# Will this change to a Trainium2 kernel pass its check?

The kernel runs 3 model parts in a row (starcoder3, gmlpb, pe) on the 8 cores of one Trainium2 chip. It is written with Tile and Bass and kept as a source tree under src/, which a build step joins into one file. The check builds it, runs it in the instruction-level simulator with the race detector on, and compares the outputs with a reference. The source before the change passes.

## The change

~~~diff
--- a/src/gmlpb/layer.py
+++ b/src/gmlpb/layer.py
@@ -68,5 +68,5 @@
         rows.collect(k, 0, "gm_x")
         block(k, 1, lambda: k.mem["gm_x"][:], meet, lambda: k.rest.send(meet, range(1, 3)))
         pe_layer.early_loads(k, "repeated", "gm_zr11")
-    return low
+    low.write()
 
--- a/src/pe/attend.py
+++ b/src/pe/attend.py
@@ -20,11 +20,11 @@
         bank=bank,
         last=head == HEADS - 1,
     )
-def run(k):
+def run(k, extra):
     m = k.mem
     weights, turned = Ring([f"pe_p{i}" for i in range(3)]), Ring([f"pe_pT{i}" for i in range(3)])
     att, banks = Attention(k, Ring(BANKS["scores"]), weights, turned, Ring(BANKS["turned"])), Ring(BANKS["beside"])
-    parts, scaled = Parts(k, banks), []
+    parts, scaled, work = Parts(k, banks), [], extra
     def project(t, j, mixed):
         cols = slice(512 * j, 512 * j + 512)
         pairs = [(m["pe_mix"][:, P * t : P * t + P], m["pe_wo"][:, 0, cols])]
@@ -33,7 +33,10 @@
         if i == 2:
             scaled.append(scale(k, 0))
         t, one = divmod(i - HEADS - 2, HEADS)
-        others = [lambda mixed: idle(k, (5, 4, 3)[min(i, 2)], banks)]
+        if i > HEADS * TILES + 2 - len(work):
+            others = [lambda mixed, one=work[i - HEADS * TILES - 3]: one(banks)]
+        else:
+            others = [lambda mixed: idle(k, (5, 4, 3)[min(i, 2)], banks)]
         return ([lambda mixed: project(t, one, mixed)] if 0 <= t < TILES else []) + others
     def mixed_out(t):
         return m["pe_mix"][:, P * t : P * t + P], k.bank(OUT)[:, 0:P]
--- a/src/pe/layer.py
+++ b/src/pe/layer.py
@@ -18,7 +18,7 @@
     k.stream.hold([behind])
     k.stream.send(what[name]())
 def late_loads(k):
-    k.stream.hold(["pe_h1"])
+    k.stream.hold(["sc_high_recv4"])
     k.stream.send([loads.weights(k, "down"), loads.weights(k, "up")])
 def send_parts(k, meet, pieces):
     for t, j in pieces:
@@ -26,7 +26,7 @@
 def gather(k, meet, name):
     for half in range(2):
         meet.gather_turned(k.mem[f"{name}{half}"][:], k.mem[f"{name}_own{half}"])
-def run(k, before):
+def run(k):
     m = k.mem
     y1 = Output(k, "y1", lambda t: m["gm_y"][16 * t : 16 * t + 16, :], 512, k.outs[1][:, :], range(4))
     quarters = [m[f"pe_out{q}"] for q in range(WIDTH // QUARTER)]
@@ -48,17 +48,15 @@
         k.rest.send(meet, range(3, 4))
         y1.send(meet)
         k.rest.fill("pe_h")
+        k.rest.send(meet, range(4, 5))
         late_loads(k)
         k.rest.sums(5)
-        for one in (*before, y1):
-            one.write()
+        high[0].send(meet)
+        y1.write()
         qkv.run(k)
         table(k, ACT.Exp)
-        k.rest.send(meet, range(4, 5))
-        high[0].send(meet)
-        attend.run(k)
+        attend.run(k, k.rest.pieces(5))
         send_parts(k, meet, [(t, j) for t in range(TILES) for j in range(COLS)])
-        k.rest.sums(5)
         late = [f"pe_recv{TILES - 1}{COLS - 1}"]
         k.sends.hold(late)
         for one in high[1:3]:
@@ -66,7 +64,7 @@
         k.stream.hold(late)
         for one in high[:2]:
             one.write()
-        warm(k, 10, "pe_parts")
+        warm(k, 8, "pe_parts")
         with section(k, "pe_mid"):
             sums, turns, spare = Ring([0, 1]), Ring([2, 3]), Ring([4])
             owned.collect_attention(k, sums)
@@ -80,7 +78,6 @@
         meet.phase_over()
         with section(k, "pe_scale"):
             owned.scale(k, 1)
-        k.sends.hold(["pe_h21"])
         for one in high[3:]:
             one.send(meet)
         owned.base(k, 1, lambda cols: m["pe_x4"][:, cols])
--- a/src/schedule.py
+++ b/src/schedule.py
@@ -25,6 +25,6 @@
     layer.queries(k)
     layer.attention(k)
     layer.mlp(k)
-    low = gm_layer.run(k)
-    pe_layer.run(k, [low])
+    gm_layer.run(k)
+    pe_layer.run(k)
 
--- a/src/starcoder3/down.py
+++ b/src/starcoder3/down.py
@@ -28,13 +28,17 @@
         k.pe.matmul(psum, picker(k, TILES - 1, ROWS), m[f"sc_low_recv{TILES - 1}"][:], start=True, stop=False)
         k.DVE.wait(k.PE.mark(k.pe.matmul(psum, w, m["sc_x1B"][:, 0:512], start=False, stop=True)))
         k.DVE.mark(k.dve.tensor_copy(m["sc_y0_last"][first:ROWS, :], psum[first:ROWS, :]))
-def high_rows(k, chunk, j, banks):
+def high_rows(k, chunk, j, banks, by_act=False):
     m, rows, cols, bank = k.mem, chunk.rows, slice(512 * j, 512 * j + 512), banks.take(k.PE)
     x1 = m[f"sc_x1{chunk.name}"]
     received = [m[f"sc_high_recv{t}"][:, 512 * (j - 1) : 512 * j] for t in chunk.tiles]
-    psum, summed = add_parts(k, bank, received, rows, [])
-    k.DVE.wait(summed)
-    point = k.DVE.mark(k.dve.tensor_tensor(x1[:, cols], psum, x1[:, cols], OP.add))
+    psum, summed = add_parts(k, bank, received, rows, [(m["ident"][0:rows, 0:rows], x1[:, cols])] if by_act else [])
+    if by_act:
+        k.ACT.wait(summed)
+        point = k.ACT.mark(k.act.copy(x1[:, cols], psum))
+    else:
+        k.DVE.wait(summed)
+        point = k.DVE.mark(k.dve.tensor_tensor(x1[:, cols], psum, x1[:, cols], OP.add))
     banks.free(point)
     return point
 assert COLS == 6
--- a/src/starcoder3/rest.py
+++ b/src/starcoder3/rest.py
@@ -36,6 +36,11 @@
                 down.high_rows(k, (A, B)[i // PIECES], 1 + i % PIECES, banks)
             banks.over(k)
         self.summed = steps.stop
+    def pieces(self, n):
+        steps = range(self.summed, self.summed + n)
+        self.summed = steps.stop
+        args = [((A, B)[i // PIECES], 1 + i % PIECES) for i in steps]
+        return [lambda banks, one=one: down.high_rows(self.k, *one, banks, by_act=True) for one in args]
     def output(self, tiles):
         k = self.k
         chunk = A if tiles.start < B.first else B
~~~

## Review

The diff changes src/pe/attend.py so that run takes extra pieces and puts them in place of idle steps. This look opens that file: how many steps does the loop run, which index does each piece get, and which ring of banks is handed to it?

~~~text
$ cat -n src/pe/attend.py | sed -n '1,60p'
1	from src.common.arena import BANKS
2	from src.common.attention import Attention, Tile
3	from src.common.order import Ring
4	from src.common.parts import Parts
5	from src.common.setup import idle
6	from src.common.weave import run as run_woven
7	from src.common.weave import weave
8	from src.pe.config import COLS, DIM, HEADS, P, TILES, TOKENS
9	from src.pe.owned import scale
10	OUT = BANKS["mixed"]
11	def query_tile(k, t, head):
12	    m, dims, bank = k.mem, slice(DIM * head, DIM * head + DIM), OUT
13	    return Tile(
14	        query=lambda: m["pe_q"][dims, P * t : P * t + P],
15	        keys=lambda: m["pe_k"][dims, :],
16	        masks=[],
17	        value=lambda j: m["pe_v"][:, j, dims],
18	        n=TILES,
19	        out=lambda: k.bank(bank)[dims, 0:P],
20	        bank=bank,
21	        last=head == HEADS - 1,
22	    )
23	def run(k):
24	    m = k.mem
25	    weights, turned = Ring([f"pe_p{i}" for i in range(3)]), Ring([f"pe_pT{i}" for i in range(3)])
26	    att, banks = Attention(k, Ring(BANKS["scores"]), weights, turned, Ring(BANKS["turned"])), Ring(BANKS["beside"])
27	    parts, scaled = Parts(k, banks), []
28	    def project(t, j, mixed):
29	        cols = slice(512 * j, 512 * j + 512)
30	        pairs = [(m["pe_mix"][:, P * t : P * t + P], m["pe_wo"][:, 0, cols])]
31	        parts.group(f"pe_part{t}{j}", m[f"pe_part{t}{j}"][:], pairs, [[mixed[t], scaled]])
32	    def pieces(i):
33	        if i == 2:
34	            scaled.append(scale(k, 0))
35	        t, one = divmod(i - HEADS - 2, HEADS)
36	        others = [lambda mixed: idle(k, (5, 4, 3)[min(i, 2)], banks)]
37	        return ([lambda mixed: project(t, one, mixed)] if 0 <= t < TILES else []) + others
38	    def mixed_out(t):
39	        return m["pe_mix"][:, P * t : P * t + P], k.bank(OUT)[:, 0:P]
40	    def everything():
41	        steps = [query_tile(k, t, head) for t in range(TILES) for head in range(HEADS)]
42	        mixed = yield from weave(k, att, steps, HEADS, mixed_out, pieces)
43	        for i in range(len(steps) + 2, HEADS * (TILES + 1) + 2):
44	            for piece in pieces(i):
45	                piece(mixed)
46	        yield
47	    run_woven(k, "pe_att", att, banks, HEADS * TILES + 3, everything(), "pe_mix")
48	    assert COLS == HEADS and TOKENS == P * TILES
~~~

Line 43 of src/pe/attend.py runs the tail up to step HEADS * (TILES + 1) + 1, and the new index is i - HEADS * TILES - 3, which reaches zero at step HEADS * TILES + 3; the ring is BANKS["beside"]. The sizes were not shown. This look at src/pe/config.py, imported on line 8, asks: what are HEADS, TILES and COLS?

~~~text
$ cat -n src/pe/config.py | sed -n '1,30p'
1	P = 128
2	TOKENS, WIDTH, HIDDEN, CORES = 384, 1024, 4096, 8
3	KT, TILES = WIDTH // P, TOKENS // P
4	HALF = KT // 2
5	ROWS = 16 * TILES
6	HEADS, DIM = 2, 64
7	SCALE = 0.125
8	UP_BLOCKS = HIDDEN // CORES // P
9	COLS = WIDTH // 512
10	QUARTER = WIDTH // 4
~~~

HEADS is 2, TILES 3 and COLS 2, so the tail loop takes i = 8 and 9. With five pieces the condition is i > 3 and the index i - 9: steps 4 to 9 would give -5 to -1, then 0. This look at src/common/weave.py, imported on line 6, asks: which values of i does weave pass, and is each returned piece executed?

~~~text
$ cat -n src/common/weave.py | sed -n '1,50p'
1	from src.common.order import section
2	def weave(k, att, steps, heads, mixed_out, pieces, act_turns=lambda i: i % 3 == 2):
3	    mixed, n = {}, len(steps)
4	    for i in range(n + 2):
5	        work = list(pieces(i))
6	        for following in ([steps[0]] if i == 0 else []) + steps[i + 1 : i + 2]:
7	            att.begin(following)
8	        if i < n:
9	            att.middle(steps[i])
10	        for piece in work[: len(work) // 2]:
11	            piece(mixed)
12	        if 0 < i <= n:
13	            att.turn(steps[i - 1], act_turns(i))
14	        for piece in work[len(work) // 2 :]:
15	            piece(mixed)
16	        if i > 1:
17	            before = steps[i - 2]
18	            done = att.product(before)
19	            if before.last:
20	                u = (i - 2) // heads
21	                out, psum = mixed_out(u)
22	                k.ACT.wait(done)
23	                mixed[u] = att.out_credit[before.bank] = k.ACT.mark(k.act.copy(out, psum))
24	        yield i
25	    return mixed
26	def run(k, name, att, banks, iterations, it, mix, before=None, after=None):
27	    with section(k, name):
28	        if before:
29	            before()
30	        for _ in range(iterations):
31	            next(it)
32	        att.over(mix)
33	        banks.over(k)
34	        if after:
35	            after()
~~~

weave passes i = 0 to 7 and executes each piece (lines 10 to 15); run advances the iterator nine times, so the tail executes i = 8 and 9, and piece 0 appears at steps 4 and 9. This look follows the rest.py hunk: which chunk and columns is piece 0, and when are the received tiles released or x1 consumed?

~~~text
$ cat -n src/starcoder3/rest.py | sed -n '1,75p'
1	from src.common.arena import BANKS
2	from src.common.order import Ring, section
3	from src.common.parts import Parts
4	from src.common.root import Output
5	from src.starcoder3 import down
6	from src.starcoder3.config import A, B, COLS, TILES
7	PIECES = COLS - 1
8	ORDER = [(1, 1), *((0, j) for j in range(1, COLS)), *((1, j) for j in range(2, COLS))]
9	ORDER += [(t, j) for t in B.tiles for j in range(1, COLS)]
10	class Rest:
11	    def __init__(self, k, gaps):
12	        self.k, self.gaps, self.made, self.sent, self.summed, self.turn = k, gaps, 0, 0, 0, 0
13	    def fill(self, gap):
14	        k, groups = self.k, range(self.made, min(self.made + self.gaps[gap], PIECES * TILES))
15	        if not groups:
16	            return
17	        self.turn += 1
18	        with section(k, f"sc_rest{self.turn}"):
19	            parts = Parts(k, Ring(BANKS["rest"]), ("act",))
20	            for g in groups:
21	                down.group(k, parts, *ORDER[g])
22	            parts.banks.over(k)
23	        self.made = groups.stop
24	    def buffers(self, tiles):
25	        return [self.k.mem[f"sc_high_recv{t}"][:] for t in tiles]
26	    def send(self, meet, tiles):
27	        assert not any(t in tiles for t, _ in ORDER[self.made :])
28	        down.send(self.k, meet, "high", tiles)
29	        self.sent = tiles.stop
30	    def sums(self, n):
31	        k, steps = self.k, range(self.summed, self.summed + n)
32	        assert self.sent >= (A.n if steps.stop <= PIECES else TILES)
33	        with section(k, f"sc_sums{self.summed}"):
34	            banks = Ring(BANKS["rest"])
35	            for i in steps:
36	                down.high_rows(k, (A, B)[i // PIECES], 1 + i % PIECES, banks)
37	            banks.over(k)
38	        self.summed = steps.stop
39	    def output(self, tiles):
40	        k = self.k
41	        chunk = A if tiles.start < B.first else B
42	        def rows(t):
43	            first = 16 * (t - chunk.first)
44	            return k.mem[f"sc_x1{chunk.name}"][first : first + 16, 512:]
45	        out = k.outs[0][128 * tiles.start : 128 * tiles.stop, 512:]
46	        return Output(k, f"y0_high{tiles.start}", rows, 512 * PIECES, out, tiles)
~~~

With PIECES = COLS - 1 and src/starcoder3/down.py asserting COLS == 6, five summed steps make chunk A, and pieces 5 to 9 chunk B, columns 1 to 5. Release was not shown there. This look follows the hunks of src/pe/layer.py: in which order stand the sends, held streams and loads that now wait on sc_high_recv4?

~~~text
$ cat -n src/pe/layer.py | sed -n '1,80p'
1	from src.common.exchange import meeting
2	from src.common.kern import ACT
3	from src.common.order import Ring, section
4	from src.common.parts import Parts
5	from src.common.root import LastOutput, Output
6	from src.common.setup import idle, table, warm
7	from src.gmlpb import rows
8	from src.pe import attend, enter, loads, mlp, owned, qkv
9	from src.pe.config import COLS, QUARTER, TILES, WIDTH
10	def early_loads(k, name, behind):
11	    repeated = [("pe_scales", ("ls_a", "ls_m")), ("pe_bias", ("b_o", "b_down"))]
12	    what = {
13	        "tables": lambda: [loads.tables(k)],
14	        "qkv": lambda: [loads.w_qkv(k)],
15	        "o": lambda: [loads.weights(k, "o")],
16	        "repeated": lambda: [loads.repeated(k, *one) for one in repeated],
17	    }
18	    k.stream.hold([behind])
19	    k.stream.send(what[name]())
20	def late_loads(k):
21	    k.stream.hold(["pe_h1"])
22	    k.stream.send([loads.weights(k, "down"), loads.weights(k, "up")])
23	def send_parts(k, meet, pieces):
24	    for t, j in pieces:
25	        meet.scatter_rows((k.mem[f"pe_recv{t}{j}"][:], k.mem[f"pe_part{t}{j}"][:]))
26	def gather(k, meet, name):
27	    for half in range(2):
28	        meet.gather_turned(k.mem[f"{name}{half}"][:], k.mem[f"{name}_own{half}"])
29	def run(k, before):
30	    m = k.mem
31	    y1 = Output(k, "y1", lambda t: m["gm_y"][16 * t : 16 * t + 16, :], 512, k.outs[1][:, :], range(4))
32	    quarters = [m[f"pe_out{q}"] for q in range(WIDTH // QUARTER)]
33	    y2 = LastOutput(k, quarters, lambda t, cols: m[f"pe_y{cols.start // QUARTER}"][16 * t : 16 * t + 16, :], k.outs[2], range(TILES))
34	    recv = [m[f"pe_recv{t}{j}"][:] for t in range(TILES) for j in range(COLS)]
35	    high = [k.rest.output(range(t, t + 1)) for t in range(5)]
36	    roots = [one.all[:] for one in (y1, *high)] + [one[:] for one in quarters]
37	    outs = [m[f"pe_h{i}"][:] for i in range(2)] + recv + [m[f"pe_h2{i}"][:] for i in range(2)] + roots
38	    outs += k.rest.buffers(range(3, 5))
39	    n = len(outs) + len(quarters)
40	    rows.collect(k, 1, "gm_y")
41	    with meeting(k, outs, n=n, phases=2, roots=len(roots)) as meet:
42	        k.rest.fill("pe_norm")
43	        enter.stats(k)
44	        enter.norm(k)
45	        gather(k, meet, "pe_h")
46	        owned.base(k, 0, lambda cols: m["gm_y"][0:48, :])
47	        k.sends.hold(["pe_h1"])
48	        k.rest.send(meet, range(3, 4))
49	        y1.send(meet)
50	        k.rest.fill("pe_h")
51	        late_loads(k)
52	        k.rest.sums(5)
53	        for one in (*before, y1):
54	            one.write()
55	        qkv.run(k)
56	        table(k, ACT.Exp)
57	        k.rest.send(meet, range(4, 5))
58	        high[0].send(meet)
59	        attend.run(k)
60	        send_parts(k, meet, [(t, j) for t in range(TILES) for j in range(COLS)])
61	        k.rest.sums(5)
62	        late = [f"pe_recv{TILES - 1}{COLS - 1}"]
63	        k.sends.hold(late)
64	        for one in high[1:3]:
65	            one.send(meet)
66	        k.stream.hold(late)
67	        for one in high[:2]:
68	            one.write()
69	        warm(k, 10, "pe_parts")
70	        with section(k, "pe_mid"):
71	            sums, turns, spare = Ring([0, 1]), Ring([2, 3]), Ring([4])
72	            owned.collect_attention(k, sums)
73	            idle(k, 8, spare)
74	            owned.norm(k, turns)
75	            sums.over(k)
76	            turns.over(k)
77	            spare.over(k)
78	        table(k, ACT.Gelu_apprx_tanh)
79	        gather(k, meet, "pe_h2")
80	        meet.phase_over()
~~~

src/pe/layer.py lines 48 to 61 show the old order: the tile 4 send stood after qkv.run and the last five sums after send_parts; the change moves both and holds late_loads on sc_high_recv4. The release was not shown. This look follows hold from line 21: where are hold, gather_turned, scatter_rows and the arrival counts defined?

~~~text
$ grep -rnE 'def (hold|send|write|gather_turned|scatter_rows|phase_over|meeting|high_rows|output|stream|early_loads|over|free|take|idle)\b|sc_high_recv|\.hold\(|class ' src
src/starcoder3/down.py:13:def send(k, meet, which, tiles):
src/starcoder3/down.py:31:def high_rows(k, chunk, j, banks):
src/starcoder3/down.py:34:    received = [m[f"sc_high_recv{t}"][:, 512 * (j - 1) : 512 * j] for t in chunk.tiles]
src/starcoder3/config.py:12:class Chunk:
src/starcoder3/layer.py:41:    k.stream.hold([f"sc_h1B{PIECES - 1}"])
src/starcoder3/layer.py:57:        k.stream.hold(["sc_recv1"])
src/starcoder3/layer.py:75:        k.stream.hold([f"sc_h2A{PIECES - 1}"])
src/starcoder3/layer.py:80:        k.stream.hold([f"sc_recv{TILES - 1}"])
src/starcoder3/layer.py:91:    k.stream.hold(["sc_h2B0"])
src/starcoder3/kv.py:31:def send(k, meet):
src/starcoder3/q.py:15:class Queries:
src/starcoder3/q.py:51:    def over(self):
src/starcoder3/plan.py:34:        at(f"sc_high_recv{t}", [128, 512 * (COLS - 1)], BF16, RD + 5120 * t, ("gm_0" if t < 2 else "gm_1" if t == 2 else "pe_in", "end"))
src/starcoder3/rest.py:10:class Rest:
src/starcoder3/rest.py:25:        return [self.k.mem[f"sc_high_recv{t}"][:] for t in tiles]
src/starcoder3/rest.py:26:    def send(self, meet, tiles):
src/starcoder3/rest.py:39:    def output(self, tiles):
src/starcoder3/attend.py:28:class Woven:
src/starcoder3/attend.py:60:def send(k, meet, t, pieces=range(COLS)):
src/starcoder3/ln1.py:44:def send(k, meet, chunk):
src/pe/layer.py:10:def early_loads(k, name, behind):
src/pe/layer.py:18:    k.stream.hold([behind])
src/pe/layer.py:21:    k.stream.hold(["pe_h1"])
src/pe/layer.py:47:        k.sends.hold(["pe_h1"])
src/pe/layer.py:63:        k.sends.hold(late)
src/pe/layer.py:66:        k.stream.hold(late)
src/pe/layer.py:83:        k.sends.hold(["pe_h21"])
src/pe/layer.py:88:        k.stream.hold(["pe_h21"])
src/common/parts.py:1:class Parts:
src/common/kern.py:9:class Engine:
src/common/kern.py:20:class Kern:
src/common/kern.py:41:    def over(self, points, *names):
src/common/arena.py:19:class Placed:
src/common/arena.py:25:class Arena:
src/common/stream.py:1:class Stream:
src/common/stream.py:6:    def hold(self, names):
src/common/stream.py:13:    def send(self, loads, **how):
src/common/order.py:2:class Line:
src/common/order.py:18:class Ring:
src/common/order.py:21:    def take(self, writer):
(65 lines in all)
~~~

Line 34 of src/starcoder3/plan.py gives sc_high_recv3 and sc_high_recv4 to the end, so the moved sums do not lose them to a later tile; hold is in src/common/stream.py. What a held stream waits for was not shown. This look asks: does hold wait for arrival or for reading, on which engine does it stall, and does it stall later entries?

~~~text
$ cat -n src/common/stream.py | sed -n '1,60p'
1	class Stream:
2	    def __init__(self, k, name, engine, depth):
3	        self.k, self.name, self.engine, self.turn = k, name, engine, 0
4	        self.held = k.tc.alloc_semaphore(f"{name}_held")
5	        self.ring = [k.tc.alloc_semaphore(f"{name}{i}") for i in range(depth)]
6	    def hold(self, names):
7	        done = {}
8	        with self.k.tc.tile_critical(name=f"{self.name}_hold{self.turn}", done=done):
9	            tensors = [self.k.mem[x][:] for x in names]
10	            self.engine.keepalive_nop([self.engine.lower_ap(x) for x in tensors])
11	            self.engine.nop().then_inc(self.held, 1)
12	            done[(self.held, 1)] = tensors
13	    def send(self, loads, **how):
14	        assert len(loads) <= len(self.ring)
15	        done = {}
16	        with self.k.tc.tile_critical(name=f"{self.name}_{self.turn}", done=done):
17	            for name, dmas, *sources in loads:
18	                sem = self.ring[self.turn % len(self.ring)]
19	                self.turn += 1
20	                for out, in_ in dmas:
21	                    self.engine.dma_start(out=out, in_=in_, **how).then_inc(sem, 16)
22	                done[(sem, 16 * len(dmas))] = [self.k.mem[x][:] for x in (name, *sources)]
~~~

The placement line of sc_high_recv4 came from src/starcoder3/plan.py, line 34. The life of sc_x1B and the tiles near it were not shown by it. This look reads that file around line 34: until which mark do sc_x1A and sc_x1B live, and which tile lies on the same bytes during the moved sums?

~~~text
$ cat -n src/starcoder3/plan.py | sed -n '1,75p'
1	from src.common.kern import BF16, F32
2	from src.starcoder3.config import A, B, CHUNKS, COLS, HEADS, KT, P, PIECE, PIECES, ROWS, TILES, TOKENS, UP_BLOCKS, WIDTH
3	SLOT = 6144
4	RA, RB, RC, RD, RE, RF, S = 0, 31232, 61952, 92672, 129536, 147968, 166400
5	def place(k, s):
6	    at = k.mem.place
7	    weights(at)
8	    first_norm(at)
9	    for i, c in enumerate(CHUNKS):
10	        at(f"sc_x1{c.name}", [c.rows, WIDTH], BF16, s + 6144 * i, ("start", "end"))
11	    s += 12288
12	    at("sc_bias_kv", [4, P], BF16, s, ("start", "sc_kv"))
13	    places = {"bias0": s, "att": s + 4096, "mix": s + 16640, "h2own": s + 20480, "end": s + 24320}
14	    attention(at, places)
15	    for g in range(PIECES):
16	        at(f"sc_h2A_own{g}", [128, PIECE, A.rows], BF16, places["bias0"] + 2048 + 384 * g, ("sc_collectA", "sc_upA"))
17	        own = (places["h2own"] + 2560, places["end"] + 3200)[g // 2] + 576 * (g % 2)
18	        at(f"sc_h2B_own{g}", [128, PIECE, B.rows], BF16, own, ("sc_collectA", "sc_upA"))
19	        at(f"sc_h2A{g}", [128, 8, PIECE, A.rows], BF16, RA + 3200 * g, ("sc_collectA", "sc_upA"))
20	        at(f"sc_h2B{g}", [128, 8, PIECE, B.rows], BF16, RA + 12800 + 4608 * g, ("sc_collectA", "sc_upB"))
21	        at(f"sc_n2A{g}", [A.rows, P * PIECE], BF16, RB + 1536 * g, ("sc_collectA", "sc_collectA"))
22	        at(f"sc_n2B{g}", [B.rows, P * PIECE], BF16, RB + SLOT + 1536 * g, ("sc_collectA", "sc_upA"))
23	    at("sc_temp2", [128, PIECE * B.rows], F32, places["att"] + 11392, ("sc_collectA", "sc_upA"))
24	    for b in range(UP_BLOCKS):
25	        at(f"sc_hidA{b}", [128, 256], BF16, places["att"] + 512 * b, ("sc_upA", "gm_1"))
26	        at(f"sc_hidB{b}", [128, 384], BF16, places["att"] + 3072 + 768 * b, ("sc_upA", "pe_in"))
27	    for t in range(TILES):
28	        part = ("sc_collectA" if t == 4 else "sc_att", "sc_att" if t < 2 else "sc_collectA")
29	        at(f"sc_part{t}", [128, WIDTH], BF16, RB + SLOT * t, part)
30	        at(f"sc_recv{t}", [128, WIDTH], BF16, RC + SLOT * t, ("sc_att", "sc_collectA"))
31	        at(f"sc_low_part{t}", [128, 512], BF16, RB + SLOT * t, ("sc_upB", "gm_0"))
32	        at(f"sc_low_recv{t}", [128, 512], BF16, RC + SLOT * t, ("sc_upA", "gm_0"))
33	        at(f"sc_high_part{t}", [128, 512 * (COLS - 1)], BF16, RB + SLOT * t + 1024, ("sc_upB" if t == 1 else "gm_0", "gm_1" if t < 3 else "pe_in"))
34	        at(f"sc_high_recv{t}", [128, 512 * (COLS - 1)], BF16, RD + 5120 * t, ("gm_0" if t < 2 else "gm_1" if t == 2 else "pe_in", "end"))
35	    at("sc_affine", [128, 4, KT], F32, places["end"] + 2560, ("start", "sc_upA"))
36	    at("vec_rows1", [128, 128], BF16, places["end"] + 2944, ("start", "sc_upA"))
37	    at("sc_affine_raw", [4 * PIECES, P * PIECE], BF16, RC + 4 * SLOT + 1280, ("start", "sc_ln1"))
38	    at("sc_y0", [16 * (TILES - 1), 512], BF16, places["end"], ("gm_0", "end"))
39	    at("sc_y0_last", [ROWS, 512], BF16, places["mix"] + 2560, ("gm_0", "gm_1"))
40	    return places
41	def weights(at):
42	    for g in range(4):
43	        at(f"sc_wk{g}", [128, 6, 256], BF16, RB + SLOT * g, ("start", "sc_kv"))
44	        at(f"sc_wv{g}", [128, 6, 256], BF16, RB + SLOT * g + 3072, ("start", "sc_kv"))
45	        at(f"sc_wq{g}", [128, 6, 384], BF16, RE + 4608 * g, ("start", "sc_q"))
46	        at(f"sc_wup{g}", [128, 6, 768], BF16, RD + 9216 * g, ("start", "sc_upB"))
47	    for h in range(HEADS):
48	        at(f"sc_wo{h}", [128, WIDTH], BF16, RF + SLOT * h, ("start", "sc_collectA"))
49	    for j in range(COLS):
50	        base, first = (RE, "sc_att") if j < 3 else (RF, "sc_upA")
51	        at(f"sc_wd{j}", [128, UP_BLOCKS, 512], BF16, base + SLOT * (j % 3), (first, "gm_1"))
52	def first_norm(at):
53	    at("sc_x_0", [ROWS, WIDTH // 2], BF16, RC, ("start", "sc_ln1"))
54	    at("sc_x_1", [ROWS, WIDTH // 2], BF16, RB + 4 * SLOT, ("start", "sc_ln1"))
55	    at("sc_temp1", [128, PIECE * B.rows], F32, RC + 4 * SLOT + 3072, ("start", "sc_ln1"))
56	    at("sc_n", [ROWS, WIDTH], BF16, RC + SLOT, ("start", "sc_ln1"))
57	    own = RC + 2 * SLOT
58	    for g in range(PIECES):
59	        at(f"sc_h1A_own{g}", [128, PIECE, A.rows], BF16, own + 384 * g, ("start", "sc_kv"))
60	        at(f"sc_h1B_own{g}", [128, PIECE, B.rows], BF16, own + 1536 + 576 * g, ("start", "sc_kv"))
61	        at(f"sc_h1A{g}", [128, 8, PIECE, A.rows], BF16, RA + 3200 * g, ("start", "sc_q"))
62	        at(f"sc_h1B{g}", [128, 8, PIECE, B.rows], BF16, RA + 12800 + 4608 * g, ("start", "sc_att"))
63	    at("sc_v_own", [128, 2, ROWS], BF16, RC + 2 * SLOT + 3840, ("start", "sc_kv"))
64	    at("sc_k_dup", [128, 8, ROWS], BF16, RC + 2 * SLOT + 4352, ("start", "sc_kv"))
65	    at("sc_v_dup", [ROWS, 8, 128], BF16, RC + 3 * SLOT, ("start", "sc_kv"))
66	    at("sc_rot_raw", [128, 2, TILES, 64], BF16, RC + 3 * SLOT + 2048, ("start", "sc_ln1"))
67	    at("vec_rows0", [128, 128], BF16, RC + 3 * SLOT + 4608, ("start", "sc_q"))
68	def attention(at, places):
69	    s = places["att"]
70	    at("sc_q", [128, HEADS, TOKENS], BF16, s, ("sc_q", "sc_att"))
71	    at("sc_kT", [128, TOKENS], BF16, s + 3840, ("sc_q", "sc_att"))
72	    at("sc_v", [128, TILES, 128], BF16, s + 5120, ("sc_kv", "sc_att"))
73	    for i in range(3):
74	        at(f"sc_p{i}", [128, 512], BF16, s + 6400 + 1024 * i, ("sc_att", "sc_att"))
75	        at(f"sc_pT{i}", [128, 512], BF16, s + 9472 + 1024 * i, ("sc_att", "sc_att"))
~~~

hold makes a keep-alive access to the tiles it names, in a section of its own; sc_x1A and sc_x1B live from start to end (plan.py lines 9 and 10), so their bytes stay their own. The new ACT copy of sc_x1B now lies in the pe_att section. This look at src/common/order.py, imported by weave.py, asks: what do section, take, free and over order at the end?

~~~text
$ cat -n src/common/order.py | sed -n '1,70p'
1	from contextlib import contextmanager
2	class Line:
3	    def __init__(self, k, engine, name):
4	        self.k, self.engine, self.count = k, engine, 0
5	        self.sem = k.tc.alloc_semaphore(name)
6	    def mark(self, instruction):
7	        instruction.then_inc(self.sem, 1)
8	        self.count += 1
9	        return self, self.count, self.k.section_id
10	    def wait(self, *points):
11	        for point in points:
12	            if isinstance(point, list):
13	                self.wait(*point)
14	            elif point and point[2] == self.k.section_id:
15	                self.engine.wait_ge(point[0].sem, point[1])
16	    def wait_own(self):
17	        self.engine.wait_ge(self.sem, self.count)
18	class Ring:
19	    def __init__(self, buffers):
20	        self.buffers, self.credit, self.turn, self.at = list(buffers), [None] * len(buffers), 0, 0
21	    def take(self, writer):
22	        self.at = self.turn % len(self.buffers)
23	        self.turn += 1
24	        writer.wait(self.credit[self.at])
25	        return self.buffers[self.at]
26	    def free(self, points, at=None):
27	        self.credit[self.at if at is None else at] = points
28	    def over(self, k):
29	        for name, points in zip(self.buffers, self.credit):
30	            if points:
31	                k.over(points, name)
32	@contextmanager
33	def section(k, name):
34	    k.section_id += 1
35	    for line in k.lines:
36	        line.count = 0
37	    k.touched, k.listed, k.users, done = {}, {}, {}, {}
38	    with k.tc.tile_critical(name=name, done=done):
39	        yield
40	        unnamed = set(k.users) - {tensor[:].tensor.name for tensor in k.touched.values()}
41	        assert not unnamed, f"{unnamed} not named in the section: Tile would wait for everything"
42	        for name, tensor in k.touched.items():
43	            points = k.listed.get(name) or k.ends(tensor)
44	            for point in points:
45	                done.setdefault((point[0].sem, point[1]), []).append(tensor[:])
46	        for line in k.lines:
47	            if line.count:
48	                done.setdefault((line.sem, line.count), [])
49	    k.touched = k.listed = None
~~~

section closes each touched tensor with its engine points, so the ACT copy of sc_x1B is published; take waits on the bank's last point. This look gathers, from the hunks that drop the pe_h21 hold and move low, the placed lines: when do the y0_high roots, pe_out, pe_x4, ident and down or up weights live, which banks form beside, and where is low written?

~~~text
$ grep -rnE 'y0_high|y0_low|"(beside|rest|mixed|scores|turned)":|BANKS =|at\(.*"(ident|pe_wdown|pe_wup|pe_down|pe_up|pe_w[a-z]*)|at\(f?"(ident|pe_w|pe_down|pe_up|pe_x4|pe_part|pe_recv|pe_out|y[0-9])|low( =|\.)|def (add_parts|write|send|group|collect_attention)|phase_over|mem\["ident"\]|place\("?f?"?(ident|y0|y1)' src
src/starcoder3/down.py:5:def group(k, parts, t, j):
src/starcoder3/down.py:13:def send(k, meet, which, tiles):
src/starcoder3/layer.py:54:        meet.phase_over()
src/starcoder3/layer.py:79:        meet.phase_over()
src/starcoder3/kv.py:31:def send(k, meet):
src/starcoder3/rest.py:26:    def send(self, meet, tiles):
src/starcoder3/rest.py:46:        return Output(k, f"y0_high{tiles.start}", rows, 512 * PIECES, out, tiles)
src/starcoder3/attend.py:60:def send(k, meet, t, pieces=range(COLS)):
src/starcoder3/ln1.py:37:        view, turned = flip(k, 5, [raw[:, j, :] for j in range(PIECE)], k.mem["ident"][:], 4 * PIECES)
src/starcoder3/ln1.py:44:def send(k, meet, chunk):
src/pe/owned.py:29:def collect_attention(k, banks):
src/pe/layer.py:23:def send_parts(k, meet, pieces):
src/pe/layer.py:80:        meet.phase_over()
src/pe/plan.py:6:    at("pe_wqkv", [128, KT, 384], BF16, RC, ("gm_1", "pe_in"))
src/pe/plan.py:7:    at("pe_wo", [128, 1, WIDTH], BF16, RC + 2 * SLOT, ("gm_1", "pe_att"))
src/pe/plan.py:8:    at("pe_wup", [128, KT, 512], BF16, RE + 8192, ("pe_in", "pe_mlp"))
src/pe/plan.py:9:    at("pe_wdown", [128, UP_BLOCKS, WIDTH], BF16, RF, ("pe_in", "pe_mlp"))
src/pe/plan.py:35:            at(f"pe_part{t}{j}", [128, 512], BF16, RA + 12800 + 2048 * t + 1024 * j, ("pe_att", "pe_mlp"))
src/pe/plan.py:36:            at(f"pe_recv{t}{j}", [128, 512], BF16, RA + 18944 + 2048 * t + 1024 * j, ("pe_in", "pe_mlp"))
src/pe/plan.py:37:    at("pe_x4", [ROWS, WIDTH], F32, RA + 25088, ("pe_in", "pe_mlp"))
src/pe/plan.py:42:        at(f"pe_out{q}", [128, TILES, QUARTER], BF16, RB + SLOT + 1536 * q, ("pe_in", "end"))
src/schedule.py:28:    low = gm_layer.run(k)
src/common/flip.py:24:    view, turned = flip(k, bank, [block(b) for b in blocks], k.mem["ident"][:], rows)
src/common/parts.py:9:    def group(self, name, out, pairs, ready=None):
src/common/arena.py:5:BANKS = {
src/common/arena.py:6:    "scores": (0, 1),
src/common/arena.py:7:    "turned": (2, 3),
src/common/arena.py:8:    "mixed": 4,
src/common/arena.py:9:    "beside": (5, 6, 7),
src/common/arena.py:17:    "rest": (6, 7),
src/common/stream.py:13:    def send(self, loads, **how):
src/common/setup.py:22:        consts.identity(k, k.mem["ident"][:])
src/common/setup.py:51:        moving = k.mem["ident"][:, 0:1].to_broadcast([128, 512])
src/common/setup.py:52:        last = k.pe.matmul(k.bank(bank), k.mem["ident"][:], moving, start=True, stop=True)
src/common/root.py:6:    def send(self, meet):
src/common/root.py:9:    def write(self):
src/common/root.py:15:    def send(self, meet, i):
src/common/root.py:20:    def write(self, i):
src/common/collect.py:5:def add_parts(k, bank, received, rows, extra, between=lambda i: None):
src/common/attention.py:21:            last = k.pe.matmul(cols, k.mem["ident"][:], k.mem[mask][:], start=False, stop=i == len(tile.masks) - 1)
(48 lines in all)
~~~

BANKS["beside"] is 5, 6, 7, so the step 9 project takes the bank freed by the ACT copy of step 7: a second read of sc_x1B is ordered after the step 4 ACT copy. The weights, pe_x4 and pe_out were placed; the y0_high roots and low's write were not shown. This look at src/pe/plan.py asks: who shares bytes with the loads and the roots?

~~~text
$ cat -n src/pe/plan.py | sed -n '1,60p'
1	from src.common.kern import BF16, F32
2	from src.pe.config import COLS, HALF, KT, QUARTER, ROWS, TILES, TOKENS, UP_BLOCKS, WIDTH
3	from src.starcoder3.plan import RA, RB, RC, RD, RE, RF, SLOT
4	def place(k, places):
5	    at, s = k.mem.place, places["att"]
6	    at("pe_wqkv", [128, KT, 384], BF16, RC, ("gm_1", "pe_in"))
7	    at("pe_wo", [128, 1, WIDTH], BF16, RC + 2 * SLOT, ("gm_1", "pe_att"))
8	    at("pe_wup", [128, KT, 512], BF16, RE + 8192, ("pe_in", "pe_mlp"))
9	    at("pe_wdown", [128, UP_BLOCKS, WIDTH], BF16, RF, ("pe_in", "pe_mlp"))
10	    at("pe_scales", [128, 2, WIDTH], BF16, RC + 3 * SLOT + 1024, ("pe_in", "pe_mlp"))
11	    at("pe_bias", [ROWS, 2, WIDTH], BF16, RC + SLOT + 1024, ("pe_in", "pe_mlp"))
12	    at("pe_rot_raw", [128, 2, TILES, 32], BF16, RC + 2 * SLOT + 4096, ("gm_1", "pe_in"))
13	    at("pe_rot_wide", [128, 2, TILES, 128], BF16, RC + 2 * SLOT + 4480, ("gm_1", "pe_in"))
14	    at("pe_cos", [128, TOKENS], BF16, RC + 4 * SLOT, ("gm_1", "pe_in"))
15	    at("pe_sin", [128, TOKENS], BF16, RC + 4 * SLOT + 1024, ("gm_1", "pe_in"))
16	    at("pe_n", [ROWS, 512], BF16, places["h2own"], ("pe_in", "pe_in"))
17	    for i in range(2):
18	        at(f"pe_h_own{i}", [128, HALF, ROWS], BF16, places["h2own"] + 1024 + 384 * i, ("pe_in", "pe_in"))
19	        at(f"pe_h2_own{i}", [128, HALF, ROWS], BF16, places["h2own"] + 1792 + 384 * i, ("pe_mid", "pe_mid"))
20	        at(f"pe_h{i}", [128, 8, HALF, ROWS], BF16, RA + 3072 * i, ("pe_in", "pe_in"))
21	        at(f"pe_h2{i}", [128, 8, HALF, ROWS], BF16, RA + 6144 + 3072 * i, ("pe_in", "pe_mlp"))
22	    at("pe_q", [128, TOKENS], BF16, s, ("pe_in", "pe_att"))
23	    at("pe_k", [128, TOKENS], BF16, s + 768, ("pe_in", "pe_att"))
24	    at("pe_v", [128, TILES, 128], BF16, s + 1536, ("pe_in", "pe_att"))
25	    for i in range(3):
26	        at(f"pe_raw{i}", [128, TOKENS], BF16, s + 7680 + 768 * i, ("pe_in", "pe_in"))
27	        at(f"pe_p{i}", [128, TOKENS], BF16, s + 7680 + 768 * i, ("pe_att", "pe_att"))
28	        at(f"pe_pT{i}", [128, TOKENS], BF16, s + 9984 + 768 * i, ("pe_att", "pe_att"))
29	    for i in range(4):
30	        turn = s + 9984 + 768 * i if i < 3 else places["mix"] + 768
31	        at(f"pe_turn{i}", [128, TOKENS], BF16, turn, ("pe_in", "pe_in"))
32	    at("pe_mix", [128, TOKENS], BF16, places["mix"], ("pe_att", "pe_att"))
33	    for t in range(TILES):
34	        for j in range(COLS):
35	            at(f"pe_part{t}{j}", [128, 512], BF16, RA + 12800 + 2048 * t + 1024 * j, ("pe_att", "pe_mlp"))
36	            at(f"pe_recv{t}{j}", [128, 512], BF16, RA + 18944 + 2048 * t + 1024 * j, ("pe_in", "pe_mlp"))
37	    at("pe_x4", [ROWS, WIDTH], F32, RA + 25088, ("pe_in", "pe_mlp"))
38	    at("pe_n2", [ROWS, WIDTH], BF16, RD + 29696, ("pe_mid", "pe_mid"))
39	    at("pe_hid", [128, UP_BLOCKS, TOKENS], BF16, places["mix"] + 768, ("pe_mlp", "pe_mlp"))
40	    for q in range(WIDTH // QUARTER):
41	        at(f"pe_y{q}", [ROWS, QUARTER], BF16, RD + 31744 + 512 * q, ("pe_mlp", "end"))
42	        at(f"pe_out{q}", [128, TILES, QUARTER], BF16, RB + SLOT + 1536 * q, ("pe_in", "end"))
43	    assert COLS == 2
~~~

plan.py gives pe_wup and pe_wdown bytes from pe_in to pe_mlp, pe_x4 RA + 25088; it does not show the y0_high roots. Those roots, the write of low and the dropped pe_h21 hold stay open. The decisive repeat rests on add_parts, listed at src/common/collect.py line 5: does it add the extra pair and each received part into one psum?

~~~text
$ cat -n src/common/collect.py | sed -n '1,40p'
1	def picker(k, t, rows):
2	    return k.mem["pick"][:, 128 - 16 * t : 128 - 16 * t + rows]
3	def shifted(k, count, shift, rows):
4	    return k.mem["wide"][0:count, 128 - shift : 128 - shift + rows]
5	def add_parts(k, bank, received, rows, extra, between=lambda i: None):
6	    psum = k.bank(bank)[0:rows, 0 : received[0].shape[-1]]
7	    pairs = [(picker(k, t, rows), part) for t, part in enumerate(received)] + extra
8	    for i, (w, m) in enumerate(pairs):
9	        between(i)
10	        last = k.pe.matmul(psum, w, m, start=i == 0, stop=i == len(pairs) - 1)
11	    return psum, k.PE.mark(last)
~~~

add_parts in src/common/collect.py lines 5 to 11 adds every received part and the identity pair into one psum, so a second run of a piece adds its parts again. The y0_high roots, the write of low and the dropped pe_h21 hold remain open. Does the run report the doubled values or another fault first?

## Verdict

1. The change runs five sums (chunk B, columns 1 to 5, rest.py lines 30 to 38) as attention pieces, copied by ACT. It also moves the tile 4 send, holds late_loads on sc_high_recv4, moves low.write() and drops the pe_h21 hold.
2. Before, sums(5) ran each step once, after send_parts (pe/layer.py line 61).
3. Now HEADS = 2 and TILES = 3, so work is used when i > 3, with index i - 9. weave passes 0 to 7; attend.py line 43 adds 8 and 9, which the ninth next executes (weave.py lines 30 and 31; HEADS * TILES + 3 = 9). Steps 4 to 8 give -5 to -1; step 9 gives 0, piece 0 again.
4. Piece 0 is B, column 1. add_parts sums the parts and the identity pair holding x1, and ACT stores it back, so the repeat adds the parts twice. Every sc_high_recv tile lives to the end (starcoder3/plan.py line 34), so the parts are likely unchanged.
5. Race on the repeat: beside has three banks; with two takes per step, project at step 9 waits for the ACT copy of step 7, after that of step 4. Closed.
6. Load hold: the tile 4 send precedes late_loads, and the sends keep their order; a deadlock is unlikely.
7. Open: y0_high roots without the pe_h21 hold, and low's write. They weigh less than step 4: wrong values in y0, columns 512 to 1023, chunk B.

Forecast: wrong values.

## The check

~~~text
tile_stack_starcoder3_gmlpb_pe.py: 50 modules, 2049 lines
Relative error of output 0 in the simulator: 1.544e-01
Relative error of output 1 in the simulator: 7.751e-03
Relative error of output 2 in the simulator: 8.249e-03
E   AssertionError: relative error 1.543883e-01 > 2e-2 in output 0
E   assert 0.154388254826129 < 0.02
1 failed
~~~

## Finding the cause

The check fails on output 0 alone, relative error 1.544e-01, with no race or read fault printed; this matches the repeated piece but does not prove it. This look at check.log asks: is any other message, warning or failing worker printed beside the comparison of output 0?

~~~text
$ grep -rnE 'rror|arning|Race|worker|uninit|conflict|column|output' check.log
6:INFO: forking 8 workers one after another
15:INFO: coresim phase fork 8 workers: 0.18s wall, 0.17s cpu in this process
17:INFO: coresim phase workers simulate: 2.16s wall, 0.01s cpu in this process
18:INFO: coresim workers (min-max): CoreSim init 0.28-0.35s, waited at start gate 0.00-0.00s, simulated 1.86-2.04s
29:E   AssertionError: relative error 1.543883e-01 > 2e-2 in output 0
37:INFO     concourse.worker_tree:worker_tree.py:479 forking 8 workers one after another
38:INFO     concourse:_compat.py:1108 coresim phase fork 8 workers: 0.18s wall, 0.17s cpu in this process
40:INFO     concourse:_compat.py:1108 coresim phase workers simulate: 2.16s wall, 0.01s cpu in this process
41:INFO     concourse:_compat.py:1108 coresim workers (min-max): CoreSim init 0.28-0.35s, waited at start gate 0.00-0.00s, simulated 1.86-2.04s
~~~

The changed index in src/pe/attend.py is the suspected line, and the exact text of the changed tree is needed for a patch. This look greps that file for the work list: how do the condition, the index and the tail loop read in the changed source?

~~~text
$ grep -rnE 'work|range\(|idle\(|HEADS \*' src/pe/attend.py
25:    weights, turned = Ring([f"pe_p{i}" for i in range(3)]), Ring([f"pe_pT{i}" for i in range(3)])
27:    parts, scaled, work = Parts(k, banks), [], extra
36:        if i > HEADS * TILES + 2 - len(work):
37:            others = [lambda mixed, one=work[i - HEADS * TILES - 3]: one(banks)]
39:            others = [lambda mixed: idle(k, (5, 4, 3)[min(i, 2)], banks)]
44:        steps = [query_tile(k, t, head) for t in range(TILES) for head in range(HEADS)]
46:        for i in range(len(steps) + 2, HEADS * (TILES + 1) + 2):
50:    run_woven(k, "pe_att", att, banks, HEADS * TILES + 3, everything(), "pe_mix")
~~~

check.log names no race, read or worker fault, only the comparison of output 0. Lines 36, 37 and 46 of the changed src/pe/attend.py confirm the count: i > 3 with index i - 9 over steps 4 to 9. This run asks: does moving the condition and the index one step later, so that steps 5 to 9 take the five pieces once each, bring output 0 under 2e-2?

The comparison rejects output 0 with relative error 1.544e-01 against 2e-2; outputs 1 and 2 hold. With HEADS = 2 and TILES = 3, weave runs pieces for i = 0 to 7 and the tail loop (src/pe/attend.py line 46) for 8 and 9. Line 36, added by the change, takes work when i > 6 + 2 - 5 = 3, six steps for five pieces. Line 37 indexes with i - 9: steps 4 to 8 give -5 to -1, step 9 gives 0. So piece 0, chunk B column 1, runs at steps 4 and 9. high_rows with by_act sums x1 and the received parts in one psum and copies it back into x1, so the second run adds the parts again. Lines 36 and 37 set this off.

~~~diff
--- a/src/pe/attend.py
+++ b/src/pe/attend.py
@@ -33,8 +33,8 @@
         if i == 2:
             scaled.append(scale(k, 0))
         t, one = divmod(i - HEADS - 2, HEADS)
-        if i > HEADS * TILES + 2 - len(work):
-            others = [lambda mixed, one=work[i - HEADS * TILES - 3]: one(banks)]
+        if i > HEADS * TILES + 3 - len(work):
+            others = [lambda mixed, one=work[i - HEADS * TILES - 4]: one(banks)]
         else:
             others = [lambda mixed: idle(k, (5, 4, 3)[min(i, 2)], banks)]
         return ([lambda mixed: project(t, one, mixed)] if 0 <= t < TILES else []) + others
~~~

Steps 5 to 9 take indices -5 to -1, each piece once, and step 4 idles. Output 0 likely falls below 2e-2, near the other two outputs, and the check likely passes. The dropped pe_h21 hold and the y0_high roots were not read to the end, but the failed run printed no race there.

~~~text
tile_stack_starcoder3_gmlpb_pe.py: 50 modules, 2049 lines
Relative error of output 0 in the simulator: 5.286e-03
Relative error of output 1 in the simulator: 7.751e-03
Relative error of output 2 in the simulator: 8.249e-03
1 passed
~~~

## Why

In src/pe/attend.py the changed condition, i > HEADS * TILES + 2 - len(work), holds for steps 4 to 9, six steps for five pieces. The index i - HEADS * TILES - 3 runs from -5 to -1 and then to 0, so piece 0 executes at steps 4 and 9. Its high_rows adds the received parts to sc_x1B, column block 1, and stores the sum back, so the parts enter twice. The failed run gave output 0 an error of 1.544e-01; with both lines shifted one step it was 5.286e-03, and the check passed. The patch also moved the first run of every piece one step later, and no run printed the wrong columns, so the repeat is not isolated from that shift.

Chunk B's in-place sums ran once per column block in the original source and in the passing version; the failed version repeated one.

Read before the verdict: src/pe/attend.py:1-60, src/pe/config.py:1-30, src/common/weave.py:1-50, src/starcoder3/rest.py:1-75, src/pe/layer.py:1-80, src/common/stream.py:1-60, src/starcoder3/plan.py:1-75, src/common/order.py:1-70, src/pe/plan.py:1-60, src/common/collect.py:1-40.
